# Will this change to a Trainium2 kernel pass its check?

The kernel runs 3 model parts in a row (tinyllama, hgrn, minicpm2) on the 8 cores of one Trainium2 chip. It is written with Tile and Bass and kept as a source tree under src/, which a build step joins into one file. The check builds it, runs it in the instruction-level simulator with the race detector on, and compares the outputs with a reference. The source before the change passes.

## The change

~~~diff
--- a/src/minicpm2/plan.py
+++ b/src/minicpm2/plan.py
@@ -5,14 +5,14 @@
 ROW = PAST + 1
 QKV = G * 2 * E + 2 * E + E
 PLAN = [
-    Buf("m_v_sb", (P, B, POS_TILES * E), BF16, "h_close", "m_attend"),
+    Buf("m_v_sb", (P, B, POS_TILES * E), BF16, "m_qkv", "m_attend"),
     Buf("m_kT", (P, PAIRS, ROW), BF16, "t_mix", "m_attend"),
     Buf("m_w_once", (P, KT, (G + 2) * E), BF16, "h_ffn", "h_ffn1"),
     Buf("m_w_qkv", (P, KT, QKV), BF16, "h_ffn1", "m_qkv"),
     Buf("m_w_o", (E, G, D), BF16, "h_ffn", "m_mix"),
-    *weights.bufs("m_w_gate", KT, HID, 1, "h_mix", "m_ffn"),
-    *weights.bufs("m_w_up", KT, HID, 1, "h_mix", "m_ffn"),
-    Buf("m_w_down", (P, HID_TILES, D), BF16, "h_close", "m_ffn"),
+    *weights.bufs("m_w_gate", KT, HID, 1, "m_qkv", "m_ffn"),
+    *weights.bufs("m_w_up", KT, HID, 1, "m_qkv", "m_ffn"),
+    Buf("m_w_down", (P, HID_TILES, D), BF16, "m_qkv", "m_ffn"),
     Buf("m_rot", (P, P), BF16, "start", "m_qkv"),
     Buf("m_pick", (P, E), BF16, "start", "m_mix"),
     Buf("m_spread", (B, HEADS), BF16, "start", "m_attend"),
--- a/src/schedule.py
+++ b/src/schedule.py
@@ -99,7 +99,7 @@
     h_enter.send_sums(kit, 1)
     mark, send_mix = project(kit, 1)
     send_mix()
-    push(m_ffn.loads(kit) + m_qkv.loads(kit) + m_oproj.loads(kit), after=mark)
+    push(m_qkv.loads(kit) + m_oproj.loads(kit), after=mark)
     for c in range(COUNT):
         h_oproj.run(kit, c)
     behind, ahead = (h_ffn.gate_up(kit, c) for c in range(COUNT))
@@ -124,7 +124,7 @@
     outputs.store_kept(kit, 0, kit.outs[0])
     tok = done.turn(1, kit.kept["h_y"][1])
     mark = m_qkv.run(kit)
-    kit.stream.push(m_cache.value_loads(kit) + m_ffn.down_loads(kit), after=mark)
+    kit.stream.push(m_cache.value_loads(kit) + m_ffn.loads(kit) + m_ffn.down_loads(kit), after=mark)
     done.store(1, tok, kit.outs[1], after=mark)
     m_attention.scores(kit)
     m_attention.mix(kit)
~~~

## Review

The change moves the start of m_v_sb, m_w_gate, m_w_up and m_w_down in src/minicpm2/plan.py to m_qkv and moves m_ffn.loads in src/schedule.py. Which files make up src/?

~~~text
$ wc -l src/*
    1 src/NAME
  206 src/build.py
   69 src/common/arena.py
   11 src/common/banks.py
   40 src/common/boxes.py
   15 src/common/chunks.py
   56 src/common/consts.py
   23 src/common/epochs.py
   10 src/common/evac.py
   23 src/common/exchange.py
   93 src/common/glu.py
   38 src/common/kit.py
   10 src/common/matmul.py
   48 src/common/norms.py
   41 src/common/outputs.py
   29 src/common/pipeline.py
   23 src/common/rope.py
    7 src/common/softmax.py
    9 src/common/steps.py
   27 src/common/stream.py
    8 src/common/types.py
   26 src/common/weights.py
   15 src/common/workspace.py
   20 src/hgrn/config.py
   20 src/hgrn/enter.py
   24 src/hgrn/ffn.py
   33 src/hgrn/oproj.py
   29 src/hgrn/plan.py
   50 src/hgrn/project.py
    8 src/hgrn/vectors.py
    8 src/main.py
   46 src/minicpm2/attention.py
   26 src/minicpm2/cache.py
   15 src/minicpm2/close.py
   26 src/minicpm2/config.py
   52 src/minicpm2/ffn.py
   27 src/minicpm2/oproj.py
   49 src/minicpm2/plan.py
   67 src/minicpm2/qkv.py
   19 src/minicpm2/setup.py
  136 src/schedule.py
   36 src/tinyllama/attention.py
   22 src/tinyllama/config.py
   35 src/tinyllama/embed.py
   31 src/tinyllama/ffn.py
   39 src/tinyllama/oproj.py
   42 src/tinyllama/plan.py
   47 src/tinyllama/qkv.py
    2 src/tinyllama/vectors.py
 1737 total
~~~

The listing names 49 files, with src/schedule.py at 136 lines and src/common/arena.py likely holding placement. What order of steps, pushes and marks does src/schedule.py set from line 60 to the end?

~~~text
$ cat -n src/schedule.py | sed -n '58,136p'
58	    t_qkv.run(kit)
59	    loads = t_ffn.loads(kit)
60	    push(vectors(kit) + m_cache.key_loads(kit) + loads[:4])
61	    t_attention.start(kit)
62	    t_attention.scores(kit, 2)
63	    t_attention.scores(kit, 1)
64	    t_attention.mix(kit, 2)
65	    t_attention.scores(kit, 0)
66	    t_attention.mix(kit, 1)
67	    t_oproj.send(kit, 1)
68	    t_attention.mix(kit, 0)
69	    t_oproj.send(kit, 0)
70	    kit.vectors.finish()
71	    h_project.biases(kit)
72	    m_setup.matrices(kit)
73	    evac = Evac(kit.nc)
74	    m_cache.turn_keys(kit, evac, range(0, 6))
75	    for c in range(COUNT):
76	        t_oproj.run(kit, c)
77	    m_cache.turn_keys(kit, evac, range(6, 12))
78	    wave = t_ffn.gate_up(kit, 0).wave_steps(4)
79	    mark = wave[0]()
80	    push(loads[4:] + t_ffn.down_loads(kit) + h_project.loads(kit) + h_oproj.loads(kit) + h_ffn.loads(kit), after=mark)
81	    steps.run(wave[1:])
82	    t_ffn.down(kit, 0)
83	def second_layer(kit):
84	    push = kit.stream.push
85	    wave = t_ffn.gate_up(kit, 1).wave_steps(4)
86	    steps.run(wave[:1])
87	    h_enter.fold_gain(kit)
88	    steps.run(wave[1:3])
89	    t_ffn.close(kit, 0)
90	    h_enter.send(kit, 0)
91	    steps.run(wave[3:])
92	    push(h_ffn.down_loads(kit))
93	    h_enter.send_sums(kit, 0)
94	    t_ffn.down(kit, 1)
95	    send_mix = project(kit, 0)[1]
96	    t_ffn.close(kit, 1)
97	    h_enter.send(kit, 1)
98	    send_mix()
99	    h_enter.send_sums(kit, 1)
100	    mark, send_mix = project(kit, 1)
101	    send_mix()
102	    push(m_ffn.loads(kit) + m_qkv.loads(kit) + m_oproj.loads(kit), after=mark)
103	    for c in range(COUNT):
104	        h_oproj.run(kit, c)
105	    behind, ahead = (h_ffn.gate_up(kit, c) for c in range(COUNT))
106	    steps.run(behind.steps()[:2])
107	    m_setup.blanks(kit)
108	    steps.run(ahead.steps())
109	    steps.run(behind.steps()[2:])
110	    with kit.tc.issue_after(behind.made.ins):
111	        m_qkv.double(kit)
112	    rest = h_ffn.down(kit, 0).steps()
113	    steps.run(h_ffn.down(kit, 1).steps())
114	    m_qkv.enter(kit)
115	    return rest
116	def project(kit, c):
117	    groups = h_project.steps(kit, c)
118	    first = groups[0]()
119	    kept = outputs.keep(kit, c, kit.kept["h_in"][c][0])
120	    steps.run(groups[1:])
121	    return first, lambda: h_oproj.send(kit, c, after=kept)
122	def third_layer(kit, rest):
123	    done = Outputs(kit)
124	    outputs.store_kept(kit, 0, kit.outs[0])
125	    tok = done.turn(1, kit.kept["h_y"][1])
126	    mark = m_qkv.run(kit)
127	    kit.stream.push(m_cache.value_loads(kit) + m_ffn.down_loads(kit), after=mark)
128	    done.store(1, tok, kit.outs[1], after=mark)
129	    m_attention.scores(kit)
130	    m_attention.mix(kit)
131	    m_oproj.run(kit, meanwhile=lambda: steps.run(rest))
132	    m_ffn.run(kit, meanwhile=lambda: last_stores(kit, done))
133	    m_close.run(kit)
134	def last_stores(kit, done):
135	    done.store(0, done.turn(0, kit.kept["h_y"][0]), kit.outs[1])
136	    outputs.store_kept(kit, 1, kit.outs[0])
~~~

The listing gives src/common/arena.py 69 lines. How does the arena turn the start and end steps of a Buf into an address, and does it let two buffers share bytes when their step ranges do not meet?

~~~text
$ cat -n src/common/arena.py | sed -n '1,69p'
1	from dataclasses import dataclass
2	from concourse import mybir
3	from src.common.chunks import BLOCK, COUNT, H, fill
4	from src.common.epochs import INDEX
5	ALIGN = 64
6	LIMIT = 212_736
7	SMALL = 1024
8	SEED = 7
9	@dataclass(frozen=True)
10	class Buf:
11	    name: str
12	    shape: tuple
13	    dtype: object
14	    born: str
15	    dies: str
16	    @property
17	    def bytes(self):
18	        n = mybir.dt.size(self.dtype)
19	        for extent in self.shape[1:]:
20	            n *= extent
21	        return -(-n // ALIGN) * ALIGN
22	    def meets(self, other):
23	        return INDEX[self.born] <= INDEX[other.dies] and INDEX[other.born] <= INDEX[self.dies]
24	def each(name, shape, dtype, born, dies):
25	    return [Buf(f"{name}{c}", fill(shape, c), dtype, born, dies) for c in range(COUNT)]
26	def split_col(name, born, dies):
27	    out = each(name, (BLOCK, H), mybir.dt.float32, born, dies)
28	    return out + [Buf(f"{name}{c}_split", fill((BLOCK, 2, H), c), mybir.dt.bfloat16, born, dies) for c in range(COUNT)]
29	def fit(order):
30	    at, top, placed = {}, 0, []
31	    for b in order:
32	        spot = 0
33	        for lo, hi in sorted((at[p.name], at[p.name] + p.bytes) for p in placed if p.meets(b)):
34	            if spot + b.bytes <= lo:
35	                break
36	            spot = max(spot, hi)
37	        at[b.name] = spot
38	        top = max(top, spot + b.bytes)
39	        placed.append(b)
40	    return at, top
41	def pack(bufs, rounds=600):
42	    order = sorted(bufs, key=lambda b: (b.bytes < SMALL, INDEX[b.born] - INDEX[b.dies], -b.bytes))
43	    large = sum(b.bytes >= SMALL for b in bufs)
44	    at, top = fit(order)
45	    seed = SEED
46	    for _ in range(rounds):
47	        if top <= LIMIT:
48	            break
49	        seed = (seed * 1103515245 + 12345) % 2**31
50	        i, j = seed // 7 % large, seed // 7919 % large
51	        trial = list(order)
52	        trial.insert(j, trial.pop(i))
53	        found = fit(trial)
54	        if found[1] <= top:
55	            order, (at, top) = trial, found
56	    assert top <= LIMIT, f"the plan needs {top} bytes a partition"
57	    return at
58	class Arena:
59	    def __init__(self, pool, bufs):
60	        self.pool, self.bufs, self.at = pool, {b.name: b for b in bufs}, pack(bufs)
61	        assert len(self.bufs) == len(bufs), "two buffers of one name"
62	    def take(self, name):
63	        b = self.bufs.pop(name)
64	        return self.pool.tile(list(b.shape), b.dtype, name=name, offset=self.at[name])
65	    def again(self, name):
66	        b = self.bufs[name]
67	        return self.pool.tile(list(b.shape), b.dtype, name=name, offset=self.at[name])
68	    def take_chunks(self, name, count):
69	        return [self.take(f"{name}{i}") for i in range(count)]
~~~

The arena lets step ranges that do not meet share bytes. With their start at m_qkv, the moved buffers may now lie on any buffer that dies in h_close, and the gate and up weights also on those that die in h_mix, h_ffn and h_ffn1. Which buffers of src/hgrn/plan.py die there?

~~~text
$ cat -n src/hgrn/plan.py | sed -n '1,29p'
1	from src.common import weights
2	from src.common.arena import Buf, each, split_col
3	from src.common.chunks import T, WIDEST
4	from src.common.types import BF16, CORES, F32, P
5	from src.hgrn.config import CH, CT, D, HID, HID_TILES, KT, OWN, PAD
6	SCRATCH = ("pre", "keep", "lose")
7	PLAN = [
8	    *weights.bufs("h_w_yuf", KT, 3 * CH + PAD, 1, "t_attend", "h_mix"),
9	    Buf("h_w_o", (CT, 2 * CORES, OWN), BF16, "t_attend", "h_ffn"),
10	    *weights.bufs("h_w_gate", KT, HID, 1, "t_attend", "h_ffn1"),
11	    *weights.bufs("h_w_up", KT, HID, 1, "t_attend", "h_ffn1"),
12	    *weights.bufs("h_w_down", CORES * len(HID_TILES), OWN, 1, "t_wave3", "h_close"),
13	    Buf("h_half_bias", (CT, 2), F32, "start", "h_mix"),
14	    *each("h_sq0", (P, 2, T), BF16, "t_wave0", "h_mix"),
15	    *each("h_ss0", (1, 2, T), BF16, "t_wave0", "h_mix"),
16	    *split_col("h_rstd0_col", "h_project", "h_mix"),
17	    *each("h_rstd0", (P, T), F32, "h_project", "h_mix"),
18	    *[Buf(f"h_{name}{m}", (CT, 3 if name == "pre" else 1, WIDEST), F32, "h_project", "h_mix") for m in range(2) for name in SCRATCH],
19	    *[b for m in range(2) for b in each(f"h_trail{m}_", (CT, 1, T), F32, "h_project", "h_mix")],
20	    *each("h_mixT", (CT, 2, T), BF16, "h_project", "h_mix"),
21	    *each("h_x1", (P, 2, T), F32, "h_mix", "h_close"),
22	    *each("h_sq", (P, 2, T), BF16, "h_mix", "h_ffn"),
23	    *each("h_gx", (P, 2, T), BF16, "h_mix", "h_ffn1"),
24	    *each("h_ss", (1, 2, T), BF16, "h_mix", "h_ffn1"),
25	    *split_col("h_rstd_col", "h_ffn", "h_ffn1"),
26	    *each("h_rstd", (P, T), F32, "h_ffn", "h_ffn1"),
27	    *each("h_hid", (P, len(HID_TILES), T), BF16, "h_ffn", "h_close"),
28	    *each("h_y", (P, 2, T), BF16, "h_ffn", "m_close"),
29	]
~~~

Lines 12, 21 and 27 of src/hgrn/plan.py end h_w_down, h_x1 and h_hid in h_close, while src/schedule.py line 131 runs the steps of h_ffn.down(kit, 0) inside m_oproj.run, after the pushes of line 127. Which of those three buffers do the steps in src/hgrn/ffn.py read?

~~~text
$ cat -n src/hgrn/ffn.py | sed -n '1,24p'
1	from src.common import glu, norms
2	from src.common.stream import Load
3	from src.common.types import CORES, P
4	from src.common.weights import Weights, rows, zipped
5	from src.hgrn.config import D, HID_TILES, KT, OWN, OWNERS
6	def loads(kit):
7	    kit.kept["h_w_gu"] = pair = [Weights(kit, f"h_w_{name}", KT, 1) for name in ("gate", "up")]
8	    return zipped(*[w.loads((0, rows(kit.ins[f"hgrn_w_m{name}"]))) for w, name in zip(pair, ("gate", "up"))])
9	def down_loads(kit):
10	    tile = kit.take("h_w_down.0")
11	    kit.kept["h_w_down"] = Weights(kit, "h_w_down", CORES * len(HID_TILES), 1, [tile])
12	    return [Load(tile, ((tile[:], rows(kit.ins["hgrn_w_mdown"][:, kit.own_clipped(OWN, D)])),))]
13	def gate_up(kit, c):
14	    gx_all, ss_all = kit.kept["h_feed"][c]
15	    rstd, hid = kit.take(f"h_rstd{c}"), kit.take(f"h_hid{c}")
16	    factors = norms.Factors(kit, ss_all[0:OWNERS], f"h_rstd_col{c}", rstd, D)
17	    feed = [(k, gx_all[:, k // 2, k % 2, :]) for k in range(KT)]
18	    return glu.GateUp(kit, feed, kit.kept["h_w_gu"], HID_TILES, factors, hid, box(kit, c))
19	def box(kit, c):
20	    return kit.boxes.hidden(c)
21	def down(kit, c):
22	    y = kit.take(f"h_y{c}")
23	    kit.kept.setdefault("h_y", []).append(y)
24	    return glu.Down(kit, box(kit, c), kit.kept["h_w_down"], HID_TILES, kit.kept["h_x1"][c][:], y[:])
~~~

src/hgrn/ffn.py builds down as glu.Down with h_w_down and h_x1, and src/schedule.py holds the steps for half 0 until m_oproj.run. Do the steps of Down in src/common/glu.py read the weight h_w_down and h_x1 at that late moment?

~~~text
$ cat -n src/common/glu.py | sed -n '78,93p'
78	    def steps(self):
79	        pairs = range(0, len(self.tiles), 2)
80	        return [*[lambda i=i: self.pair(i) for i in pairs], self.leave]
81	    def pair(self, first):
82	        nc, t, last = self.kit.nc, self.out.shape[-1], len(self.tiles)
83	        if first == 0:
84	            self.ps = self.kit.bank("acc", [P, 2, t])
85	        for r in range(self.box.shape[1]):
86	            for i in range(first, min(first + 2, last)):
87	                for j in range(2):
88	                    begin, end = first == r == i == j == 0, r == self.box.shape[1] - 1 and i == last - 1
89	                    lhsT = self.w.at(r * last + i, j * P, P)
90	                    done = nc.tensor.matmul(self.ps[:, j, :], lhsT, self.box[:, r, i, :], start=begin, stop=end, skip_group_check=True)
91	                    self.arrived.setdefault(first // 2, done)
92	    def leave(self):
93	        self.kit.nc.vector.tensor_add(self.out, self.ps[:], self.x1)
~~~

Lines 89 to 93 of src/common/glu.py read the weight and x1 in the late steps. So h_w_down and h_x10 are read inside m_oproj.run, after the four tiles are taken. Which constants size the buffers?

~~~text
$ grep -rnE '^[A-Z][A-Z_0-9a-z]*(, [A-Z][A-Z_0-9a-z]*)* = [^m]' src
src/minicpm2/config.py:2:B = 24
src/minicpm2/config.py:3:PAIRS = 12
src/minicpm2/config.py:4:D = 1536
src/minicpm2/config.py:5:KT = 12
src/minicpm2/config.py:6:G = 3
src/minicpm2/config.py:7:E = 64
src/minicpm2/config.py:8:PAST = 640
src/minicpm2/config.py:9:POS_TILES = 5
src/minicpm2/config.py:10:HEADS = B * G
src/minicpm2/config.py:11:HID = 480
src/minicpm2/config.py:12:HID_TILES = 4
src/minicpm2/config.py:13:SCALE = 0.125
src/minicpm2/config.py:14:DEPTH = 0.194
src/minicpm2/config.py:15:OWNERS = 6
src/minicpm2/config.py:16:SHARDS = {
src/minicpm2/plan.py:5:ROW = PAST + 1
src/minicpm2/plan.py:6:QKV = G * 2 * E + 2 * E + E
src/minicpm2/plan.py:7:PLAN = [
src/minicpm2/ffn.py:7:STARTS = [*range(0, (HID_TILES - 1) * P, P), HID - P]
src/minicpm2/ffn.py:8:SKIP = (HID_TILES - 1) * P - STARTS[-1]
src/minicpm2/cache.py:4:LOADS = 4
src/minicpm2/qkv.py:8:Q, K = G * 2 * E, 2 * E
src/common/outputs.py:4:PLAN = [
src/common/arena.py:5:ALIGN = 64
src/common/arena.py:6:LIMIT = 212_736
src/common/arena.py:7:SMALL = 1024
src/common/arena.py:8:SEED = 7
src/common/banks.py:2:BANK_BYTES = 2048
src/common/banks.py:3:RINGS = {"acc": (0, 1, 2, 3, 4, 5), "wide": (0, 2, 4), "tr": (6, 7)}
src/common/stream.py:3:RING = 24
src/common/epochs.py:1:ORDER = (
src/common/epochs.py:23:INDEX = {name: i for i, name in enumerate(ORDER)}
src/common/consts.py:4:MASKED = -1.0e30
src/common/consts.py:5:PLAN = [
src/common/chunks.py:1:TOKENS = 384
src/common/chunks.py:2:WIDTHS = (256, 128)
src/common/chunks.py:3:STARTS = (0, 256)
src/common/chunks.py:4:COUNT = len(WIDTHS)
src/common/chunks.py:6:BLOCK = 128
src/common/chunks.py:7:BLOCKS = tuple(w // BLOCK for w in WIDTHS)
(88 lines in all)
~~~

The lines of src/common/arena.py give pool.tile an offset, but not the pool or the list of all plans. Which memory pool does src/schedule.py open for the arena, with what other pools and which layers in order, in lines 1 to 57?

~~~text
$ cat -n src/schedule.py | sed -n '1,57p'
1	from src.common import boxes, consts, outputs, steps, workspace
2	from src.common.arena import Arena
3	from src.common.banks import Banks
4	from src.common.chunks import COUNT
5	from src.common.evac import Evac
6	from src.common.exchange import Line
7	from src.common.kit import Kit
8	from src.common.outputs import Outputs
9	from src.common.stream import Stream
10	from src.common.types import PE, POOL
11	from src.hgrn import enter as h_enter
12	from src.hgrn import ffn as h_ffn
13	from src.hgrn import oproj as h_oproj
14	from src.hgrn import plan as h_plan
15	from src.hgrn import project as h_project
16	from src.hgrn import vectors as h_vectors
17	from src.minicpm2 import attention as m_attention
18	from src.minicpm2 import cache as m_cache
19	from src.minicpm2 import close as m_close
20	from src.minicpm2 import ffn as m_ffn
21	from src.minicpm2 import oproj as m_oproj
22	from src.minicpm2 import plan as m_plan
23	from src.minicpm2 import qkv as m_qkv
24	from src.minicpm2 import setup as m_setup
25	from src.tinyllama import attention as t_attention
26	from src.tinyllama import embed as t_embed
27	from src.tinyllama import ffn as t_ffn
28	from src.tinyllama import oproj as t_oproj
29	from src.tinyllama import plan as t_plan
30	from src.tinyllama import qkv as t_qkv
31	from src.tinyllama import vectors as t_vectors
32	def run(tc, ins, outs):
33	    plan = [*consts.PLAN, *workspace.PLAN, *boxes.PLAN, *outputs.PLAN, *t_plan.PLAN, *h_plan.PLAN, *m_plan.PLAN]
34	    with tc.sbuf_pool(name="arena", bufs=1) as sbuf, tc.psum_pool(name="banks", bufs=1) as psum:
35	        arena = Arena(sbuf, plan)
36	        mail = boxes.Boxes(arena)
37	        kit = Kit(tc, tc.nc, ins, outs, arena, Banks(psum), Stream(tc), mail, Line(tc, mail.all()))
38	        with tc.manual_schedule(engines={PE, POOL}):
39	            first_loads(kit)
40	            first_layer(kit)
41	            third_layer(kit, second_layer(kit))
42	def first_loads(kit):
43	    push = kit.stream.push
44	    push(t_embed.loads(kit))
45	    kit.start()
46	    push(t_embed.small_loads(kit) + t_qkv.loads(kit))
47	    kit.find_core()
48	    push(t_oproj.loads(kit))
49	def vectors(kit):
50	    t_vectors.add(kit)
51	    h_vectors.add(kit)
52	    m_setup.vectors(kit)
53	    return kit.vectors.loads()
54	def first_layer(kit):
55	    push = kit.stream.push
56	    t_qkv.double_key(kit)
57	    t_embed.run(kit)
~~~

Lines 33 to 35 of src/schedule.py join all seven plans in one Arena on sbuf, so h_w_down and the moved buffers share one space. The rule for tiles at overlapping offsets decides between a cycle and a clobbered read. What do the pages of docs say about offset tiles, reuse of their bytes, release and a cycle?

~~~text
$ grep -rnE 'offset=|same bytes|overlapping tile|older tile|release|deadlock' docs
(library or docs, not printed)
~~~

In docs/trainium-docs/programming-models/02-tile.md, line 48 is on tiles placed with offset=. Does a first write wait for the users of the older tile in those lines, and also for reads written later in the program?

~~~text
$ cat -n docs/trainium-docs/programming-models/02-tile.md | sed -n '46,66p'
(library or docs, not printed)
~~~

Line 48 of 02-tile.md says of tiles placed with offset= that a tile's first write waits until earlier-written tiles that occupy the same space have been used for the last time; it does not mention later-written reads separately. The documentation makes the first write of m_v_sb wait for the last use of h_w_down, if placed there. Which engine reads m_v_sb in src/minicpm2/attention.py, and does that read stand before the late matmuls of src/common/glu.py line 90?

~~~text
$ cat -n src/minicpm2/attention.py | sed -n '1,46p'
1	from src.common import softmax
2	from src.common.types import BF16, P
3	from src.minicpm2.config import E, G, HEADS, PAIRS, PAST, POS_TILES
4	def scores(kit):
5	    nc = kit.nc
6	    qb, kT = kit.kept.pop("m_qb"), kit.kept.pop("m_kT")
7	    s = kit.bank("wide", [HEADS, 1024])
8	    for lo, hi in ((0, 512), (512, PAST + 1)):
9	        for i in range(PAIRS):
10	            done = nc.tensor.matmul(s[:, lo:hi], qb[:, i * HEADS : (i + 1) * HEADS], kT[:, i, lo:hi], start=i == 0, stop=i == PAIRS - 1)
11	    p, pT, top, total = (kit.take(f"m_{name}") for name in ("p", "pT", "top", "sum"))
12	    diag = kit.kept.pop("m_diag")
13	    softmax.exponentials(kit, s[:, 0 : PAST + 1], p[:], top[:], total[:])
14	    softmax.divide(kit, p[:], total[:])
15	    ps = kit.bank("tr", [P, POS_TILES + 1, HEADS], dtype=BF16)
16	    for slot in range(POS_TILES + 1):
17	        j = slot % POS_TILES
18	        nc.tensor.transpose(ps[:, slot, :], p[:, j * P : (j + 1) * P], kit.consts.ident[0:HEADS, 0:HEADS])
19	    nc.vector.tensor_copy(pT[:, 0 : POS_TILES + 1, :], ps[:])
20	    nc.vector.tensor_mul(diag[:, 0, :], kit.consts.ident[0:HEADS, 0:HEADS], p[:, PAST : PAST + 1].to_broadcast([HEADS, HEADS]))
21	    kit.kept["m_weights"] = (pT, diag)
22	    return done
23	def mix(kit):
24	    nc = kit.nc
25	    pT, diag = kit.kept.pop("m_weights")
26	    values = kit.kept["m_v_sb"][:].rearrange("p b n -> p (b n)")
27	    ps = kit.bank("acc", [P, 3, HEADS])
28	    nc.tensor.matmul(ps[:, 0:2, :], kit.kept["m_v_rep"][:], diag[:], start=True, stop=False)
29	    flat_p, flat_ps = pT[:].rearrange("p j c -> p (j c)"), ps[:].rearrange("p d c -> p (d c)")
30	    blocks = PAIRS * POS_TILES
31	    for block in range(blocks):
32	        (b0, j0), b1 = divmod(2 * block, POS_TILES), (2 * block + 1) // POS_TILES
33	        slot = j0 + 1
34	        nc.tensor.matmul(
35	            two(flat_ps, b0 * G, HEADS + b1 * G),
36	            values[:, block * P : (block + 1) * P],
37	            two(flat_p, j0 * HEADS + b0 * G, slot * HEADS + b1 * G),
38	            start=False,
39	            stop=block == blocks - 1,
40	        )
41	    halves = kit.kept["m_halves"] = kit.take("m_halves")
42	    for half in range(2):
43	        part = slice(E * half, E * half + E)
44	        nc.vector.tensor_copy(halves[part, :], ps[part, half, :])
45	def two(flat, a, b):
46	    return flat[:, a : a + 2 * (b - a)].rearrange("p (d s) -> p d s", d=2)[:, :, 0:G]
~~~

Lines 31 to 36 of src/minicpm2/attention.py read m_v_sb with nc.tensor.matmul before m_oproj.run. Does manual_schedule hold the engine PE to program order, per docs?

~~~text
$ grep -rnE 'manual_schedule|BassTileRelease|Deadlock detected' docs/trainium-docs/programming-models/02-tile.md
(library or docs, not printed)
~~~

Lines 184 and 206 of 02-tile.md answer yes: inside the region a listed engine keeps written order, and the compile stops where an instruction lacks a pool slot and nothing but a later instruction of its own engine would free it. Line 246 makes a release depend on all accessors. Does the check stop the changed kernel at the cycle between m_v_sb and h_w_down?

## Verdict

1. The change starts m_v_sb, m_w_gate.0, m_w_up.0 and m_w_down at m_qkv, so by Buf.meets (arena.py 22) they may share bytes with rows ending in h_close.
2. That end is early for half 0: schedule.py 131 runs rest inside m_oproj.run. glu.py 89-90 reads h_w_down on nc.tensor there and line 93 reads h_x10. Before, starts at h_close or h_mix kept these bytes apart.
3. A hand run of fit: h_w_down lies at 158016-174400, m_v_sb at 158016-173376 (15360 bytes). h_x10 (116800-118848) lies under m_w_gate.0 (116800-128320). The top stays below LIMIT 212736.
4. By 02-tile.md 48 and 246, the first write of m_v_sb waits for the last use of h_w_down, the late matmuls. attention.py 34-36 reads m_v_sb on nc.tensor earlier in the program. schedule.py 38 fixes PE to written order. Load waits for late matmuls, these stand behind m_attention.mix, and that waits for the load: a cycle.
5. The overlap of h_x10 alone is likely only a delay. The cycle weighs most and should stop the build.

Forecast: deadlock.

## The check

~~~text
tile_stack_tinyllama_hgrn_minicpm2.py: 47 modules, 1579 lines
E   concourse.bass_interp.DeadlockException: Deadlock detected!
E   Tile m_v_sb_2713 (needed by I-3433, InstRemoteWaitInc from src/common/stream.py:17) is waiting for a slot of tag 'offset=158016 bytes=15360 bufs=1 align_bytes=32' of pool 'arena' (bufs=1); live tiles on the bytes of that tag's free slots: h_w_down.0_1666.
E   Tile m_w_gate.0_2714 (needed by I-3438, InstRemoteWaitInc from src/common/stream.py:17) is waiting for a slot of tag 'offset=116800 bytes=11520 bufs=1 align_bytes=32' of pool 'arena' (bufs=1); live tiles on the bytes of that tag's free slots: h_x10_2098.
E   If tiles on the same bytes must be live at the same time, give one of them other bytes, for example with offset= or a larger ring window.
Core 0 deadlocked waiting for tile slot m_v_sb_2713 (space=SB, bytes=1966080, tag=Some("offset=158016 bytes=15360 bufs=1 align_bytes=32_arena_95")) in I-3433
Core 0 deadlocked waiting for tile slot m_w_gate.0_2714 (space=SB, bytes=1474560, tag=Some("offset=116800 bytes=11520 bufs=1 align_bytes=32_arena_95")) in I-3438
(cores stuck: [0]; every core's waits and its program are in check.log)
1 failed
~~~

## Finding the cause

The check answered yes: Tile's scheduler stopped with m_v_sb at offset 158016 waiting for h_w_down.0, and it also named m_w_gate.0 at 116800 waiting for h_x10. Does a start at h_close for the four buffers, with the moved loads left as the change has them, pass the build and the run?

src/hgrn/plan.py lines 12 and 21 end h_w_down and h_x10 in h_close, yet src/schedule.py line 131 runs rest inside m_oproj.run, where src/common/glu.py lines 89 to 93 still read both. The change starts the four buffers at m_qkv, so Buf.meets no longer keeps them off those bytes. The load of m_v_sb waits for the late PE matmuls on h_w_down. PE keeps its written order (src/schedule.py line 38), so they stand behind the matmuls of src/minicpm2/attention.py lines 34 to 36, which wait for that load. The edited m_v_sb row of src/minicpm2/plan.py closed the cycle.

~~~diff
--- a/src/minicpm2/plan.py
+++ b/src/minicpm2/plan.py
@@ -5,14 +5,14 @@
 ROW = PAST + 1
 QKV = G * 2 * E + 2 * E + E
 PLAN = [
-    Buf("m_v_sb", (P, B, POS_TILES * E), BF16, "m_qkv", "m_attend"),
+    Buf("m_v_sb", (P, B, POS_TILES * E), BF16, "h_close", "m_attend"),
     Buf("m_kT", (P, PAIRS, ROW), BF16, "t_mix", "m_attend"),
     Buf("m_w_once", (P, KT, (G + 2) * E), BF16, "h_ffn", "h_ffn1"),
     Buf("m_w_qkv", (P, KT, QKV), BF16, "h_ffn1", "m_qkv"),
     Buf("m_w_o", (E, G, D), BF16, "h_ffn", "m_mix"),
-    *weights.bufs("m_w_gate", KT, HID, 1, "m_qkv", "m_ffn"),
-    *weights.bufs("m_w_up", KT, HID, 1, "m_qkv", "m_ffn"),
-    Buf("m_w_down", (P, HID_TILES, D), BF16, "m_qkv", "m_ffn"),
+    *weights.bufs("m_w_gate", KT, HID, 1, "h_close", "m_ffn"),
+    *weights.bufs("m_w_up", KT, HID, 1, "h_close", "m_ffn"),
+    Buf("m_w_down", (P, HID_TILES, D), BF16, "h_close", "m_ffn"),
     Buf("m_rot", (P, P), BF16, "start", "m_qkv"),
     Buf("m_pick", (P, E), BF16, "start", "m_mix"),
     Buf("m_spread", (B, HEADS), BF16, "start", "m_attend"),
~~~

The check likely passes. By hand, m_v_sb moves to 177472 and m_w_qkv ends at 206656, below LIMIT 212736; h_w_down stays at 158016 and h_x10 moves to 174400, so neither shares bytes with the four buffers. The later push of the gate and up loads stays.

~~~text
tile_stack_tinyllama_hgrn_minicpm2.py: 47 modules, 1579 lines
Relative error of output 0 in the simulator: 4.787e-03
Relative error of output 1 in the simulator: 6.377e-03
Relative error of output 2 in the simulator: 6.126e-03
1 passed
~~~

The fix was run again with one part left out at a time (lines of the changed kernel):
- src/minicpm2/plan.py:8: needed; without it: E   concourse.bass_interp.DeadlockException: Deadlock detected!
- src/minicpm2/plan.py:13: not needed, the check passes without it.

What is left of the fix, which passes:

~~~diff
--- a/src/minicpm2/plan.py
+++ b/src/minicpm2/plan.py
@@ -5,7 +5,7 @@
 ROW = PAST + 1
 QKV = G * 2 * E + 2 * E + E
 PLAN = [
-    Buf("m_v_sb", (P, B, POS_TILES * E), BF16, "m_qkv", "m_attend"),
+    Buf("m_v_sb", (P, B, POS_TILES * E), BF16, "h_close", "m_attend"),
     Buf("m_kT", (P, PAIRS, ROW), BF16, "t_mix", "m_attend"),
     Buf("m_w_once", (P, KT, (G + 2) * E), BF16, "h_ffn", "h_ffn1"),
     Buf("m_w_qkv", (P, KT, QKV), BF16, "h_ffn1", "m_qkv"),
~~~

## Why

The change starts m_v_sb at m_qkv in src/minicpm2/plan.py, while src/hgrn/plan.py ends h_w_down at h_close, so Buf.meets in src/common/arena.py no longer keeps the two apart. Yet rest, run inside m_oproj.run, still reads h_w_down on PE. The load of m_v_sb waits for those matmuls; on PE, listed in manual_schedule, they follow the matmuls of m_attention.mix, which need that load. The build stopped with m_v_sb waiting on h_w_down.0. Restoring h_close for m_v_sb alone passes, with the other moved buffers still at m_qkv; leaving that row out deadlocks again. To carry away: the build failed where m_v_sb shared bytes with h_w_down while its reads stood on PE ahead of h_w_down's late reads, and it held where the start at h_close kept the two apart.

Read before the verdict: src/schedule.py:58-136, src/common/arena.py:1-69, src/hgrn/plan.py:1-29, src/hgrn/ffn.py:1-24, src/common/glu.py:78-93, src/schedule.py:1-57, docs/trainium-docs/programming-models/02-tile.md:46-66, src/minicpm2/attention.py:1-46.
